# Will this change to a Trainium2 kernel pass its check?

The kernel runs 3 model parts in a row (fnetb, mingru, cerebras) on the 8 cores of one Trainium2 chip. It is written with Tile and Bass and kept as a source tree under src/, which a build step joins into one file. The check builds it, runs it in the instruction-level simulator with the race detector on, and compares the outputs with a reference. The source before the change passes.

## The change

~~~diff
--- a/src/common/exchange.py
+++ b/src/common/exchange.py
@@ -41,6 +41,8 @@
         self.cast.arrives(G.remote_dma_broadcast_local_sem_inc)
         arrived.arrives(16)
         if settle:
+            for k in range(1, 9):
+                G.wait_ge(arrived.sem, 2 * k)
             wait(G, *self.cast.now)
         c.pool.by(G.nop())
     def arms(self, send, landed=None):
--- a/src/plan.py
+++ b/src/plan.py
@@ -25,6 +25,6 @@
     first, y, o = [*up, *down, *keys(0, 2), *gates[:1]], sides[:3], sides[3:]
     rows = [*tables, *early_rows, lambda: load_rows(core), *(row for pair in zip(first, small) for row in pair), *first[len(small) :]]
     rows += [*gates[1:], *keys(2, 4), *y, *o, *keys(4, 7), *gated[:2], *early(0, 2), *keys(7, 10), *gated[2:], *gated_down, *early(2, 8)]
-    rows += [*keys(10, 16), *later(8, 13), *heads[:5], ("rows",), *heads[5:], *later(13, 16), *dense[:4], ("mix",), *dense[4:7], ("x",), *dense[7:]]
+    rows += [*keys(10, 16), *later(8, 13), *heads[:5], ("rows",), *heads[5:], *later(13, 16), *dense]
     core.stream.list(rows)
 
~~~

## Review

The change adds a loop of G.wait_ge on arrived.sem at 2 * k for k from 1 to 8 in common/exchange.py, and drops the markers ("mix",) and ("x",) from the row list in plan.py. This read asks how the exchange's semaphores are set, incremented and waited on.

~~~text
$ cat -n src/common/exchange.py | sed -n '1,75p'
1	from concourse.libnrt import PhysicalAddress
2	from concourse.replica_groups import get_dma_mask_from_physical, logical_to_physical_core_id
3	from src.common import blocks
4	from src.common.tick import Tick, wait
5	ARMS = 128
6	def route(arm, rank):
7	    there = PhysicalAddress.from_phys(logical_to_physical_core_id(arm.logical - arm.logical % 8 + rank))
8	    return dict(pid=there.pnc, routing_id=there.rid, dma_engine_mask=get_dma_mask_from_physical(arm.pa.phys, there.phys))
9	def engines(to):
10	    return bin(to["dma_engine_mask"]).count("1")
11	def share_out(arm, rank):
12	    to, narrow = route(arm, rank), min(route(arm, r)["dma_engine_mask"] for r in range(8))
13	    if to["dma_engine_mask"] != narrow:
14	        to["dma_engine_mask"] &= ~narrow
15	    assert engines(to) == 8, to
16	    return to
17	class Links:
18	    def __init__(self, core):
19	        tick = lambda name: Tick(core.tc, name, fresh=True)
20	        self.core = core
21	        self.sent, self.lent, self.cast, self.read = (tick(n) for n in ("sent", "lent", "cast", "read"))
22	        self.pair, self.shared = ([tick(f"{n}{e}") for e in range(4)] for n in ("pair", "shared"))
23	        self.ends, self.mix, self.x = (tick(n) for n in ("ends_in", "mix_in", "x_in"))
24	        self.hidden = [tick(f"hidden_in{n}") for n in range(3)]
25	        self.rows, self.stats, self.slices = (tick(n) for n in ("rows_in", "stats_in", "slices_in"))
26	        self.calm = {mark: tick(f"calm_{mark}") for mark in ("rows", "mix", "x")}
27	        self.hello = tick("hello")
28	        self.root = [tick(f"root{i}") for i in range(3)]
29	        self.reads = dict.fromkeys(range(8), 0)
30	        self.waited = dict.fromkeys(range(8), 0)
31	    def to_pair(self, arrived, read, theirs, mine):
32	        c = self.core
33	        for arm in c.POOL.switch_core_id(n=ARMS):
34	            c.POOL.remote_dma(theirs, mine, arrived.sem, read.sem, **route(arm, arm.logical % 8 ^ 1))
35	        arrived.arrives(16)
36	        read.arrives(16)
37	        return c.pool.by(c.POOL.nop())
38	    def gather(self, arrived, theirs, mine, settle=True):
39	        c, G = self.core, self.core.POOL
40	        G.remote_dma_broadcast_einops(theirs, mine, arrived.sem, self.cast.sem, repeat="R p f -> S p R f")
41	        self.cast.arrives(G.remote_dma_broadcast_local_sem_inc)
42	        arrived.arrives(16)
43	        if settle:
44	            wait(G, *self.cast.now)
45	        c.pool.by(G.nop())
46	    def arms(self, send, landed=None):
47	        c, after = self.core, dict(self.reads)
48	        for arm in c.POOL.switch_core_id(n=ARMS):
49	            rank = arm.logical % 8
50	            after[rank] = self.reads[rank] + send(arm, rank)
51	            if landed:
52	                if after[rank] > self.waited[rank]:
53	                    c.POOL.wait_ge(self.read.sem, after[rank])
54	                landed(rank)
55	        self.reads = after
56	        if landed:
57	            self.waited = dict(after)
58	        return c.pool.by(c.POOL.nop())
59	    def transfer(self, arm, rank, arrived, theirs, mine, by=route):
60	        to = by(arm, rank)
61	        self.core.POOL.remote_dma(theirs, mine, arrived.sem, self.read.sem, **to)
62	        return engines(to)
63	    def fan_out(self, arrived, theirs, mine, await_=(), calm=False):
64	        G, transfer = self.core.POOL, self.transfer
65	        def send(arm, rank):
66	            return sum(transfer(arm, r, arrived, theirs, mine(r), share_out) for r in range(8)) if rank == blocks.FIRST else 0
67	        def landed(rank):
68	            if calm and rank == blocks.FIRST:
69	                self.rise("rows")
70	            for tick in await_:
71	                G.wait_ge(tick.sem, 8)
72	        return self.arms(send, landed if await_ else None)
73	    def rise(self, mark):
74	        self.core.POOL.nop().then_inc(self.calm[mark].sem, 1)
75	    def calm_down(self, mark):
~~~

Lines 38 to 45 showed arrived.arrives(16); the added waits on the same arrived.sem stand before the cast wait. The rise and calm_down code that uses marks starts at line 73. This search asks where the marks, the stream's list and its pump are defined and read.

~~~text
$ grep -rnE 'marks|stream|def pump|class Stream' src
src/schedule.py:17:    plan.stream(c)
src/schedule.py:41:    c.stream.pump()
src/schedule.py:59:    c.stream.pump()
src/schedule.py:63:    c.stream.pump()
src/schedule.py:82:    c.stream.pump()
src/schedule.py:103:    c.stream.pump()
src/schedule.py:108:    c.stream.pump()
src/schedule.py:116:    c.stream.pump()
src/schedule.py:119:    c.stream.pump()
src/schedule.py:130:    c.stream.pump()
src/schedule.py:144:    c.stream.pump()
src/schedule.py:147:    c.stream.pump()
src/schedule.py:157:    c.stream.pump()
src/schedule.py:171:    c.stream.pump()
src/common/core.py:4:from src.common.stream import Stream
src/common/core.py:17:        self.stream = Stream(self)
src/common/core.py:20:        self.listed += self.table + self.stream.ticks
src/common/core.py:23:        self.marks = {}
src/common/stream.py:21:class Stream:
src/common/stream.py:42:    def pump(self):
src/common/stream.py:53:            if row[0] in c.marks:
src/common/stream.py:54:                wait(c.SP, *c.marks[row[0]])
src/common/stream.py:55:            return row[0] in c.marks
src/common/exchange.py:95:        c.marks = {mark: (tick, tick.arrives(1)) for mark, tick in self.calm.items()}
src/fnetb/down.py:4:    w = c.stream.use(*(f"fdown{k}" for k in range(6)))
src/fnetb/down.py:21:        c.stream.free(*(f"fdown{k}" for k in range(6)))
src/fnetb/columns.py:5:    w = c.stream.use("cos_d", "sin_d")
src/fnetb/columns.py:17:        c.stream.free("cos_d", "sin_d")
src/fnetb/up.py:9:    w = c.stream.use(*(f"fup{k}" for k in range(6)))
src/fnetb/up.py:27:    c.stream.free(*(f"fup{k}" for k in range(6)))
src/plan.py:14:def stream(core):
src/plan.py:29:    core.stream.list(rows)
src/mingru/gates.py:15:    return lambda k: core.stream.by_name[f"{name}{k // 2}"].tensor[:, k % 2, 128 * f : 128 * f + 128]
src/mingru/gates.py:18:    c.stream.use(*(f"g{n}{k}" for n in "fu" for k in range(3)))
src/mingru/gates.py:39:        c.stream.free(*(f"g{n}{k}" for n in "fu" for k in range(3)))
src/mingru/sides.py:13:    core.stream.use(*(f"gy{k}" for k in range(3)))
src/mingru/sides.py:18:    c.stream.free(*(f"gy{k}" for k in range(3)))
src/mingru/up.py:8:    loads = c.stream.use(*(f"{n}{k}" for n in ("mg", "mu") for k in range(2)))
src/mingru/up.py:25:    c.stream.free(*(f"{n}{k}" for n in ("mg", "mu") for k in range(2)))
src/mingru/out.py:4:    w = c.stream.use(*(f"{name}{k}" for k in range(chunks // 2)))
(55 lines in all)
~~~

The stream class and pump lie in common/stream.py, and lines 53 to 55 make SP wait on a mark's tick. This read asks how rows are queued, where their slots lie, and what a mark's wait guards.

~~~text
$ cat -n src/common/stream.py | sed -n '1,80p'
1	from src.common.arena import REGION
2	from src.common.tick import Tick, wait, waits
3	UNIT, UNITS, DEPTH = 1536, REGION["ring"][1] // 1536, 6
4	RUN = 1536
5	PART = 2048
6	def cut(out, source):
7	    shape = out.shape
8	    n, d = (1, shape[1]) if len(shape) == 2 else shape[1:]
9	    run = RUN if 2 * d > RUN else None
10	    if len(shape) == 2:
11	        k = -(-2 * d // PART)
12	        return [(out[:, i * d // k : (i + 1) * d // k], source[:, i * d // k : (i + 1) * d // k], run) for i in range(k)]
13	    if run:
14	        return [(out[:, i, :], source[:, i, :], run) for i in range(n)]
15	    step = -(-n // -(-2 * n * d // PART))
16	    return [(out[:, i : min(i + step, n), :], source[:, i : min(i + step, n), :], None) for i in range(0, n, step)]
17	class Load:
18	    def __init__(self, name, source, shape, units, at):
19	        self.name, self.source, self.shape, self.units, self.at = name, source, shape, units, at
20	        self.tensor, self.landed, self.freed = None, [], None
21	class Stream:
22	    def __init__(self, core):
23	        self.core, self.ticks = core, [Tick(core.tc, f"load{i}") for i in range(DEPTH)]
24	        self.rows, self.loads, self.by_name, self.next, self.head, self.issued = [], [], {}, 0, 0, 0
25	        self.flown, self.depth = [], DEPTH
26	        self.placed = []
27	    def list(self, rows):
28	        for row in rows:
29	            if callable(row) or len(row) != 4:
30	                self.rows.append(row)
31	                continue
32	            name, source, shape, units = row
33	            if self.head % UNITS + units > UNITS:
34	                self.head += UNITS - self.head % UNITS
35	            load = Load(name, source, shape, units, self.head)
36	            self.head += units
37	            self.rows.append(load)
38	            self.loads.append(load)
39	            self.by_name[name] = load
40	    def limit(self, depth):
41	        return lambda: setattr(self, "depth", depth)
42	    def pump(self):
43	        while self.next < len(self.rows) and self.write(self.rows[self.next]):
44	            self.next += 1
45	    def write(self, row):
46	        c = self.core
47	        if isinstance(row, Load):
48	            return self.ring_load(row)
49	        if callable(row):
50	            row()
51	            return True
52	        if len(row) == 1:
53	            if row[0] in c.marks:
54	                wait(c.SP, *c.marks[row[0]])
55	            return row[0] in c.marks
56	        if row[4] not in c.free:
57	            return False
58	        self.placed += self.fly(row[3], row[1], row[2], c.free[row[4]])
59	        return True
60	    def fly(self, out, source, tensor, free):
61	        c, raised = self.core, []
62	        for to, piece, run in cut(out, source):
63	            tick = self.ticks[len(self.flown) % DEPTH]
64	            if len(self.flown) >= self.depth:
65	                wait(c.SP, *self.flown[-self.depth])
66	            waits(c.SP, free)
67	            self.flown.append((tick, tick.by(c.SP.dma_start(out=to, in_=piece, max_dma_last_dim=run), 16)))
68	            raised.append(self.flown[-1])
69	            c.holds(tick, tensor)
70	        return raised
71	    def ring_load(self, load):
72	        c, i = self.core, self.issued
73	        over = [x for x in self.loads[:i] if x.at < load.at + load.units - UNITS and x.at + x.units > load.at - UNITS]
74	        if any(x.freed is None for x in over):
75	            return False
76	        load.tensor = c.mem.place(load.name, "ring", load.at % UNITS * UNIT, load.shape)
77	        load.landed = self.fly(load.tensor[:], load.source, load.tensor, [(c.pe, max(x.freed for x in over))] if over else [])
78	        self.issued += 1
79	        return True
80	    def use(self, *names):
~~~

Stream lines 52 to 55 showed that a mark makes SP wait once c.marks holds it and stops the pump until then, while ring_load line 77 and fly lines 64 to 66 keep separate waits for slots, depth and free memory. Hazards: intermediate counts met by different increments, an overwrite that leaned on a mark, a blocked Pool, an unwaited calm increment. This read asks how Tick counts, waits and clears.

~~~text
$ cat -n src/common/tick.py | sed -n '1,80p'
1	class Tick:
2	    def __init__(self, tc, name, fresh=False):
3	        self.sem = tc.alloc_semaphore(name, fresh=fresh)
4	        self.name, self.n, self.base, self.seen = name, 0, 0, {}
5	    def by(self, ins, k=1):
6	        ins.then_inc(self.sem, k)
7	        self.n += k
8	        return self.n
9	    def arrives(self, k):
10	        self.n += k
11	        return self.n
12	    @property
13	    def now(self):
14	        return self, self.n
15	def wait(eng, tick, value):
16	    if value > max(tick.base, tick.seen.get(id(eng), 0)):
17	        eng.wait_ge(tick.sem, value - tick.base)
18	        tick.seen[id(eng)] = value
19	def waits(eng, pairs):
20	    for tick, value in pairs:
21	        wait(eng, tick, value)
~~~

Tick lines 9 to 18 showed that a wait names a cumulative value minus base and that arrives adds to n; no clear stands there. This search asks which docs pages state rules on a wait whose value several increments can reach, or partial counts of a remote transfer.

~~~text
$ grep -rnE 'SemaphoreRace|semaphore race|race detector|partial (count|wait)|intermediate (count|value)|any order|different (increments|DMAs)' docs
(library or docs, not printed)
~~~

The docs search pointed to 05-dma-engines.md line 152, on counts below a transfer's full count. This read asks what the DMA page says about values in between.

~~~text
$ cat -n docs/trainium-docs/engines/05-dma-engines.md | sed -n '140,165p'
(library or docs, not printed)
~~~

The DMA page states, for a DMA that raises its semaphore by 16, that a count in between does not show which bytes landed. This search asks for a second side of the gathers: the wait_ge lines in src/, and the lines that name the Links ticks mix, x, ends or hidden.

~~~text
$ grep -rnE 'wait_ge|links\.(mix|x|ends|hidden)|arrived\.|calm\[|\.cast' src
src/common/tick.py:17:        eng.wait_ge(tick.sem, value - tick.base)
src/common/exchange.py:21:        self.sent, self.lent, self.cast, self.read = (tick(n) for n in ("sent", "lent", "cast", "read"))
src/common/exchange.py:34:            c.POOL.remote_dma(theirs, mine, arrived.sem, read.sem, **route(arm, arm.logical % 8 ^ 1))
src/common/exchange.py:35:        arrived.arrives(16)
src/common/exchange.py:40:        G.remote_dma_broadcast_einops(theirs, mine, arrived.sem, self.cast.sem, repeat="R p f -> S p R f")
src/common/exchange.py:41:        self.cast.arrives(G.remote_dma_broadcast_local_sem_inc)
src/common/exchange.py:42:        arrived.arrives(16)
src/common/exchange.py:44:            wait(G, *self.cast.now)
src/common/exchange.py:53:                    c.POOL.wait_ge(self.read.sem, after[rank])
src/common/exchange.py:61:        self.core.POOL.remote_dma(theirs, mine, arrived.sem, self.read.sem, **to)
src/common/exchange.py:71:                G.wait_ge(tick.sem, 8)
src/common/exchange.py:74:        self.core.POOL.nop().then_inc(self.calm[mark].sem, 1)
src/common/exchange.py:80:        return self.arms(send, lambda rank: G.wait_ge(arrived.sem, 96) if rank == 0 else None)
src/common/exchange.py:88:            c.POOL.wait_ge(self.hello.sem, 16)
src/mingru/carry.py:29:    c.links.gather(c.links.ends, mem["steps_t"][:], mem["step_t"][:])
src/mingru/carry.py:36:    wait(c.PE, *c.links.ends.now)
src/cerebras/mix.py:27:    c.links.gather(c.links.mix, mem["all_mix"][:], mem["mix_t"][:])
src/cerebras/widen.py:9:        wait(eng, *c.links.x.now)
src/cerebras/dense.py:24:        c.links.gather(c.links.hidden[n], theirs[:], mine, settle=n == 2)
src/cerebras/dense.py:35:        wait(c.PE, *c.links.hidden[n].now)
src/cerebras/out.py:11:    wait(c.PE, *c.links.mix.now)
src/cerebras/out.py:28:    c.links.gather(c.links.x, mem["all_x"][:], x[:])
~~~

src/ showed a wait_ge on self.read.sem, and 8, 96 and 16 as the raw counts. This search asks whether any line other than the stream's places a tensor in the ring, and what its region is.

~~~text
$ grep -rnE '"ring"|REGION|def dense\(|"up[0-9{]|"all_x"|"all_mix"|"mix_t"' src
src/common/arena.py:3:REGION = {"const": (0, 7168), "keys": (7168, 49152), "values": (56320, 49152), "ring": (105472, 67584), "act": (173056, 39744)}
src/common/arena.py:12:        start, size = REGION[region]
src/common/stream.py:1:from src.common.arena import REGION
src/common/stream.py:3:UNIT, UNITS, DEPTH = 1536, REGION["ring"][1] // 1536, 6
src/common/stream.py:76:        load.tensor = c.mem.place(load.name, "ring", load.at % UNITS * UNIT, load.shape)
src/cerebras/mix.py:19:    v = c.dve.by(c.DVE.tensor_copy(mem["mix_t"][:], out[:, 0:192]))
src/cerebras/mix.py:21:    c.holds(c.dve, mem["mix_t"], out)
src/cerebras/mix.py:27:    c.links.gather(c.links.mix, mem["all_mix"][:], mem["mix_t"][:])
src/cerebras/mix.py:28:    c.holds(c.pool, mem["mix_t"], mem["all_mix"])
src/cerebras/widen.py:7:    c, mem, x, rows = core, core.mem, core.mem["all_x"], core.mem["wide_rows"]
src/cerebras/plan.py:7:    "all_mix": ("act", 26112, (128, 8, 192), BF),
src/cerebras/plan.py:8:    "all_x": ("act", 18432, (128, 8, 102), F32), "x_sent": ("act", 29600, (128, 102), F32), "h_t": ("act", 3072, (128, 12, 64), BF), "q_t": ("act", 4608, (128, 192), BF),
src/cerebras/plan.py:11:    "fourfold": ("act", 23040, (64, 3, 4, 128), BF), "weights_t": ("act", 34656, (128, 4, 192), BF), "mix_t": ("act", 36192, (128, 192), BF),
src/cerebras/plan.py:28:def dense(ins):
src/cerebras/out.py:14:        lhsT = mem["all_mix"][:, 2 * g : 2 * g + 2, :].rearrange("p r (b h) -> p h (r b)", h=3)[:, i]
src/cerebras/out.py:18:    c.holds(c.pe, *c.names("ident", "x_slice", "ones", "o_bias", "all_mix"), c.bank[0])
src/cerebras/out.py:28:    c.links.gather(c.links.x, mem["all_x"][:], x[:])
src/cerebras/out.py:30:    c.holds(c.pool, x, mem["all_x"])
~~~

The search listed stream.py line 76 as the one line in src/ that places a tensor in the ring, from byte 105472 for 67584 bytes, with act starting at 173056. This read asks whether the dense rows all have four fields and so go through ring_load.

~~~text
$ cat -n src/cerebras/plan.py | sed -n '16,50p'
16	}
17	def by_fours(source):
18	    return source.rearrange("b h s e -> (b h s e)").rearrange("(q p x) -> p q x", p=128, x=512)
19	def keys(ins, first, last):
20	    source = by_fours(ins["cerebras_k_past"])
21	    return [(f"key{i}", source[:, 3 * i : 3 * i + 3, :], (128, 3, 512), 2) for i in range(first, last)]
22	def values(ins, tensor, first, last, key):
23	    source = by_fours(ins["cerebras_v_past"])
24	    return [(f"value{i}", source[:, 3 * i : 3 * i + 3, :], tensor, tensor[:, 3 * i : 3 * i + 3, :], key) for i in range(first, last)]
25	def heads(ins):
26	    fours = lambda name: ins[name].rearrange("(k c p) d -> k p c d", p=128, c=4)
27	    return [(f"c{n}{k}", fours(f"cerebras_w_{n}")[k], (128, 4, 384), 2) for n in "qkv" for k in range(3)]
28	def dense(ins):
29	    up = ins["cerebras_w_up"].rearrange("(k c p) d -> k p c d", p=128, c=2)
30	    down = ins["cerebras_w_down"].rearrange("(k c p) d -> k p c d", p=128, c=8)
31	    rows = [("co", ins["cerebras_w_o"].rearrange("(c p) d -> p c d", p=128), (128, 12, 192), 3)]
32	    return rows + [(f"cu{k}", up[k], (128, 2, 768), 2) for k in range(6)] + [(f"cd{k}", down[k], (128, 8, 192), 2) for k in range(6)]
~~~

The dense rows have four fields each (cerebras/plan.py lines 31 and 32), so they go through ring_load and its pe waits. The detector's own rule on a count below 16 is open. The question now is whether the run stops at the waits on 2 to 14.

## Verdict

1. The change makes a settling gather wait on arrived.sem at 2, 4, up to 16 before the cast wait, and drops the stream's mix and x marks.
2. Memory: src/cerebras/plan.py lines 31 and 32 give the dense rows four fields, so ring_load (stream.py lines 73 to 77) places them. It keeps the pe wait on freed loads, and fly keeps the depth wait. Line 76 is the one line placing a tensor in the ring, which ends at 105472 + 67584 = 173056, where act starts. The marks guarded no bytes there.
3. Order: the marks made SP wait (stream.py line 54). Dropping them removes waits and leaves the row order. calm_mix and calm_x are now unread.
4. Blocking: each core issues its broadcast at line 40 before waiting, so 16 likely arrives and Pool likely goes on.
5. Count: arrives(16) at line 42 is the total of the broadcasts, likely 2 from each of 8 cores. Nothing read orders the senders. Before, readers waited on the total (carry.py 36, out.py 11, widen.py 9). Now a wait at 2 can be met by any sender's increments, and likewise up to 14. The DMA page states, for a DMA that raises its semaphore by 16, that a count in between does not show which bytes landed. The detector's rule is unread, so this is open, and it weighs most: likely a semaphore race.

Forecast: semaphore race.

## The check

~~~text
tile_stack_fnetb_mingru_cerebras.py: 51 modules, 1692 lines
E   concourse.bass_interp.WorkerRaceCondition: Worker process crashed during simulation: 1 (exit code 1), 2 (exit code 1), 3 (exit code 1), 4 (exit code 1), 5 (exit code 1), 6 (exit code 1), 7 (exit code 1), 8 (exit code 1)
E   Worker 1 raised bass_rust.SemaphoreRace: core 4 (I-3570) increments semaphore 134:ends_in from 2 to 4 and is ordered neither after Pool (I-3576)'s wait for it >= 2 nor after core 0 (I-3570) (incremented it to 2), which that wait counted: on hardware it may land first and be what that wait saw instead.
E   (The other workers' errors are in this exception's `raised`, and on stderr.)
1 failed
~~~

## Finding the cause

The check answered the question: the run stopped with SemaphoreRace at a wait for ends_in >= 2, which core 0 and core 4 can each meet. The question for this patch is whether one wait for the total of arrived, in place of the eight, passes the check with the marks still dropped.

Worker 1, which is core 0, reports semaphore ends_in: core 4's broadcast raises it from 2 to 4, and Pool's wait for ends_in >= 2 counted core 0's own increment to 2. ends_in belongs to links.ends, which src/mingru/carry.py line 29 passes to gather with settle at its default of True. In gather, the loop that the change added waits on arrived.sem at 2, 4, up to 16. The message shows two senders adding 2 each with no order between them, so either can be the one that meets the wait at 2. Without the loop, the readers wait for arrived.now, the total of 16 from arrived.arrives(16), as carry.py line 36 does for PE. The loop set the race off; the message does not name the dropped marks.

~~~diff
--- a/src/common/exchange.py
+++ b/src/common/exchange.py
@@ -41,8 +41,7 @@
         self.cast.arrives(G.remote_dma_broadcast_local_sem_inc)
         arrived.arrives(16)
         if settle:
-            for k in range(1, 9):
-                G.wait_ge(arrived.sem, 2 * k)
+            wait(G, *arrived.now)
             wait(G, *self.cast.now)
         c.pool.by(G.nop())
     def arms(self, send, landed=None):
~~~

The check likely passes: Pool's one wait for 16 needs the increments of all the senders, so no order among them can change what it counted, and each core sends before it waits. The dropped mix and x marks likely stay harmless, since ring_load keeps its pe waits; a report on the calm semaphores remains the risk.

~~~text
tile_stack_fnetb_mingru_cerebras.py: 51 modules, 1691 lines
Relative error of output 0 in the simulator: 3.646e-03
Relative error of output 1 in the simulator: 6.453e-03
Relative error of output 2 in the simulator: 7.478e-03
1 passed
~~~

## Why

In src/common/exchange.py, the loop added to gather makes Pool wait, where settle is on, for arrived.sem at 2, 4, up to 16. For the gather in src/mingru/carry.py that semaphore is ends_in, and core 0 and core 4 each add 2 to it. The check stopped with SemaphoreRace: Pool's wait for at least 2 counted core 0's increment, while core 4's was ordered after neither that wait nor core 0's increment. The patch put one wait for the total of 16 in place of the eight and left the mix and x marks out; that version passed, so the waits below 16 made the check fail, not the dropped marks. In these runs, a wait for part of a gather's count, which either of two unordered senders could meet, failed, while waits for the gather's total held.

Read before the verdict: src/common/exchange.py:1-75, src/common/stream.py:1-80, src/common/tick.py:1-80, docs/trainium-docs/engines/05-dma-engines.md:140-165, src/cerebras/plan.py:16-50.
